# Will this change to a Trainium2 kernel pass its check?

The kernel runs 3 model parts in a row (w2v, aftf, olmo1) on the 8 cores of one Trainium2 chip. It is written with Tile and Bass and kept as a source tree under src/, which a build step joins into one file. The check builds it, runs it in the instruction-level simulator with the race detector on, and compares the outputs with a reference. The source before the change passes.

## The change

~~~diff
--- a/src/aftf/mlp.py
+++ /dev/null
@@ -1,28 +0,0 @@
-from src.aftf import config as c
-from src.common.kit import ACT, P
-from src.common.matmul import accumulate
-def swap_in(k):
-    h = k.sb("a_h2")
-    k.exchange.swap(h[:, 1].rearrange("p a j -> p (a j)"), h[:, 0].rearrange("p a j -> p (a j)"), h[:])
-def up(k, f, ring):
-    x, w, bias = k.sb("a_h2"), k.stream.get(f"a_up{f // 4}"), k.params["aftf"].col(k, "aftf_b_mup")
-    ps, at = ring.next()[:, 0, : 2 * c.OWN], f % 4 * P
-    accumulate(k, ps, [(w[:, a, at : at + P], x[:, :, a, :]) for a in range(8)])
-    hid = k.sb("a_hid")[:, f].rearrange("p s j -> p (s j)")
-    k.nc.scalar.activation(hid, ps, ACT.Gelu_apprx_tanh, bias=bias[:, f : f + 1])
-    if f % 4 == 3:
-        k.stream.free(f"a_up{f // 4}")
-def down(k, f, acc):
-    w, hid = k.stream.get(f"a_down{f // 4}"), k.sb("a_hid")[:, f].rearrange("p s j -> p (s j)")
-    for d in range(8):
-        acc.add(k, d, w[:, f % 4, d * P : d * P + P], hid, last=f == c.TILES - 1)
-    if f % 4 == 3:
-        k.stream.free(f"a_down{f // 4}")
-def swap_out(k, acc):
-    away, back = k.sb("a_away"), k.sb("a_back")
-    beside = acc.rows[:, :, :, c.OWN :]
-    k.nc.vector.tensor_copy(acc.like(away[:]), beside)
-    k.exchange.swap(back[:].rearrange("p a j -> p (a j)"), away[:].rearrange("p a j -> p (a j)"), back[:])
-def add_back(k, acc):
-    acc.add_columns(k, k.sb("a_back"))
-
--- a/src/aftf/outproj.py
+++ b/src/aftf/outproj.py
@@ -15,7 +15,7 @@
             acc.add(k, d, w[:, r % 4, d * 128 : d * 128 + 128], k.sb("a_mixed")[:, r, :], last=r == 7)
     k.stream.free("a_o0", "a_o1")
 def norm(k, acc, banks, idle):
-    t, out = k.params["aftf"], k.sb("a_h2")[:, 0]
+    t, out = k.params["aftf"], k.sb("a_mlp_h")[:, 0]
     gain, bias = t.col(k, "aftf_g_m"), t.col(k, "aftf_b_m")
     column_norm(k, "a_ln", acc.all, out, c.EPS, banks, like=acc.like, gain=gain, bias=bias, idle=idle)
     acc.add_bias(k, "aftf_b_mdown")
--- a/src/aftf/plan.py
+++ b/src/aftf/plan.py
@@ -1,4 +1,5 @@
 from src.aftf import config as c
+from src.common import mlp
 from src.common.arena import Region
 from src.common.kit import BF16, F32, P
 from src.common.norm import column_work
@@ -29,22 +30,16 @@
         r("a_mix", (P, 8, n), BF16, MIX, OUT),
         r("a_mix_own", (P, 8, n), BF16, c.OPENED, OUT),
         r("a_mixed", (P, 8, n), BF16, OUT, OUT),
-        r("a_h2", (P, 2, 8, n), BF16, OUT, 99),
-        r("a_hid", (P, c.TILES, 2, n), BF16, MLP, MLP),
-        r("a_away", (P, 8, n), BF16, MLP, HAND),
-        r("a_back", (P, 8, n), BF16, OUT, 99),
+        *mlp.regions("a_mlp", n, c.TILES, (OUT, HAND), (MLP, HAND)),
         r("y1T", (P, 8, n), BF16, HAND, 24),
         r("y1_rows", (P, c.WIDTH), BF16, HAND, 24),
     ]
 def loads(ins):
     cols = lambda name: ins[name].rearrange("(a p) f -> p a f", p=P)
-    four, eight = [P, 4, 1024], [P, 8, 512]
+    four = [P, 4, 1024]
     out = []
     for x in "kvqo":
         w = cols("aftf_w_" + x)
         out += [Load(f"a_{x}{i}", tuple(four), [(0, four, w[:, 4 * i : 4 * i + 4, :])]) for i in range(2)]
-    up, down = cols("aftf_w_mup"), cols("aftf_w_mdown")
-    out += [Load(f"a_up{i}", tuple(eight), [(0, eight, up[:, :, 512 * i : 512 * i + 512])]) for i in range(4)]
-    out += [Load(f"a_down{i}", tuple(four), [(0, four, down[:, 4 * i : 4 * i + 4, :])]) for i in range(4)]
-    return out
+    return out + mlp.loads("a", ins["aftf_w_mup"], ins["aftf_w_mdown"])
 
--- a/src/common/matmul.py
+++ b/src/common/matmul.py
@@ -7,7 +7,7 @@
         each, pitch = 8 // tile.shape[1], pitch or n
         self.n, self.each, self.begun = n, each, set()
         self.rows = tile[:, :, : each * pitch].rearrange("p b (e t) -> p b e t", e=each)
-        self.all = self.rows[:, :, :, :n]
+        self.all, self.beside = self.rows[:, :, :, :n], self.rows[:, :, :, n:]
     def like(self, ap):
         return ap.rearrange("p (b e) t -> p b e t", e=self.each)
     def add(self, k, i, stationary, moving, last=False):
--- a/src/common/mlp.py
+++ b/src/common/mlp.py
@@ -1,32 +1,55 @@
-from src.common.kit import ACT, P
+from src.common.arena import Region
+from src.common.kit import ACT, BF16, P
 from src.common.matmul import accumulate
 from src.common.stream import Load
 BLOCK = 512
-BLOCKS = 8
-def mlp_loads(tag, w_up, w_down):
+def loads(tag, w_up, w_down):
     up = w_up.rearrange("(a p) f -> p a f", p=P)
     down = w_down.rearrange("(a p) f -> p a f", p=P)
-    ups = [(f"{tag}_up{b}", [P, 8, BLOCK], up[:, :, b * BLOCK : b * BLOCK + BLOCK]) for b in range(BLOCKS)]
-    downs = [(f"{tag}_down{b}", [P, 4, 1024], down[:, 4 * b : 4 * b + 4, :]) for b in range(BLOCKS)]
-    return [Load(name, tuple(shape), [(0, shape, source)]) for name, shape, source in ups + downs]
-class Mlp:
-    def __init__(self, k, tag, x, hid, b_up, acc, ring, frees):
-        self.k, self.tag, self.x, self.hid, self.b_up, self.acc, self.ring = k, tag, x, hid, b_up, acc, ring
-        self.frees = frees
-    def up(self, f):
-        k, n, at, name = self.k, self.x.shape[2], f % 4 * P, f"{self.tag}_up{f // 4}"
-        w, ps = k.stream.get(name), self.ring.next()[:, 0, :n]
-        accumulate(k, ps, [(w[:, a, at : at + P], self.x[:, a, :]) for a in range(8)])
-        k.nc.scalar.activation(self.hid[:, f, :], ps, ACT.Gelu_apprx_tanh, bias=self.b_up[:, f : f + 1])
+    blocks = range(w_up.shape[1] // BLOCK)
+    out = [(f"{tag}_up{b}", [P, 8, BLOCK], up[:, :, b * BLOCK : b * BLOCK + BLOCK]) for b in blocks]
+    out += [(f"{tag}_down{b}", [P, 4, 1024], down[:, 4 * b : 4 * b + 4, :]) for b in blocks]
+    return [Load(name, tuple(shape), [(0, shape, source)]) for name, shape, source in out]
+def regions(name, n, tiles, opened, work):
+    return [
+        Region(name + "_h", (P, 2, 8, n), BF16, *opened),
+        Region(name + "_back", (P, 8, n), BF16, *opened),
+        Region(name + "_hid", (P, tiles, 2, n), BF16, *work),
+        Region(name + "_away", (P, 8, n), BF16, *work),
+    ]
+class PairMlp:
+    def __init__(self, k, name, tag, b_up, frees=True):
+        self.k, self.name, self.tag, self.b_up, self.frees = k, name, tag, b_up, frees
+        self.h, self.hid = k.sb(name + "_h"), k.sb(name + "_hid")
+        self.tiles, self.n = self.hid.shape[1], self.hid.shape[3]
+    def swap_in(self):
+        flat = lambda side: self.h[:, side].rearrange("p a j -> p (a j)")
+        self.k.exchange.swap(flat(1), flat(0), self.h[:])
+    def up(self, f, ring):
+        k, at, name = self.k, f % 4 * P, f"{self.tag}_up{f // 4}"
+        w, ps = k.stream.get(name), ring.next()[:, 0, : 2 * self.n]
+        accumulate(k, ps, [(w[:, a, at : at + P], self.h[:, :, a, :]) for a in range(8)])
+        out = self.hid[:, f].rearrange("p s j -> p (s j)")
+        k.nc.scalar.activation(out, ps, ACT.Gelu_apprx_tanh, bias=self.b_up[:, f : f + 1])
         if self.frees and f % 4 == 3:
             k.stream.free(name)
-    def down(self, f):
+    def down(self, f, acc, side=None):
         k, name = self.k, f"{self.tag}_down{f // 4}"
-        w = k.stream.get(name)
+        w, hid = k.stream.get(name), self.hid[:, f]
+        moving = hid.rearrange("p s j -> p (s j)") if side is None else hid[:, side, :]
         for d in range(8):
-            self.acc.add(k, d, w[:, f % 4, d * P : d * P + P], self.hid[:, f, :], last=f == 31)
-        if self.frees and f % 4 == 3:
+            acc.add(k, d, w[:, f % 4, d * P : d * P + P], moving, last=f == self.tiles - 1)
+        if self.frees and f % 4 == 3 and side != 1:
             k.stream.free(name)
-    def calls(self):
-        return [lambda f=f: self.up(f) for f in range(32)] + [lambda f=f: self.down(f) for f in range(32)]
+    def swap_out(self, partial, like):
+        away, back = self.k.sb(self.name + "_away"), self.k.sb(self.name + "_back")
+        self.k.nc.vector.tensor_copy(like(away[:]), partial)
+        flat = lambda tile: tile[:].rearrange("p a j -> p (a j)")
+        self.k.exchange.swap(flat(back), flat(away), back[:])
+    def add_back(self, acc):
+        acc.add_columns(self.k, self.k.sb(self.name + "_back"))
+    def ups(self, ring):
+        return [lambda f=f: self.up(f, ring) for f in range(self.tiles)]
+    def downs(self, acc, side=None):
+        return [lambda f=f: self.down(f, acc, side) for f in range(self.tiles)]
 
--- a/src/main.py
+++ b/src/main.py
@@ -11,8 +11,8 @@
 from src.olmo1 import plan as olmo1_plan
 from src.w2v import config as wc
 from src.w2v import plan as w2v_plan
-BEHIND = {"heads": "w_down1", "values": "a_o1", "mixed": "a_up1", "normed": "o_gate3"}
-SLOTS = [(0, 99)] * 17 + [(4, 11)] * 4
+BEHIND = {"heads": "a_k1", "mixed": "a_up1", "normed": "o_gate3"}
+SLOTS = [(0, 99)] * 17
 SBUF_BYTES = 207 * 1024
 def input_shard_spec():
     return wc.SPLIT | ac.SPLIT | oc.SPLIT
--- a/src/schedule.py
+++ b/src/schedule.py
@@ -1,18 +1,18 @@
 from src.aftf import enter as a_enter
 from src.aftf import handover as a_hand
 from src.aftf import mix as a_mix
-from src.aftf import mlp as a_mlp
 from src.aftf import near
 from src.aftf import outproj as a_out
-from src.aftf import config as ac
 from src.common import consts, exchange, params
 from src.common.arena import BankRing
-from src.common.mlp import Mlp
+from src.common.matmul import Columns
+from src.common.mlp import PairMlp
 from src.common.norm import ROOT_SET
 from src.common.order import Filler
 from src.common.warm import warm
 from src.olmo1 import down, enter as o_enter, fold, gateup, reduce
 from src.olmo1 import config as oc
+from src.w2v import config as c_w
 from src.w2v import handover, load, norm_in, outproj, pipeline
 GELU_SET, EXP_SET, SILU_SET = "gelu_apprx_tanh_and_others", "exp_and_others", "silu_and_others"
 def run(k):
@@ -20,10 +20,11 @@
     with exchange.opened(k, ["mix_own"], 2):
         first(k)
         attention(k, ring)
-    with exchange.opened(k, ["a_k_all", "a_v_all", "a_mix_own"], 4, [k.images[0][:, :]]):
+    received = ["w_a_h", "w_a_back", "w_b_h", "w_b_back", "a_k_all", "a_v_all", "a_mix_own"]
+    with exchange.opened(k, received, 8, [k.images[0][:, :]]):
         late = w2v(k, ring)
         acc = aftf_mix(k, ring, late)
-    with exchange.opened(k, ["a_h2", "a_back", "o_n_all", "o_recv"], 14, [image[:, :] for image in k.images]):
+    with exchange.opened(k, ["a_mlp_h", "a_mlp_back", "o_n_all", "o_recv"], 14, [image[:, :] for image in k.images]):
         olmo1(k, ring, aftf_mlp(k, ring, acc, late))
 def first(k):
     nc = k.nc
@@ -49,64 +50,76 @@
     norm_in.turn_own(k, ring((0, 1)))
     for i, name in enumerate(("w2v", "aftf", "olmo1")):
         k.params[name].turn(k, 2 + i)
-    accs = {"a": outproj.begin(k, "a", k.arena.bank(5)), "b": outproj.begin(k, "b", k.arena.bank(6, 2))}
+    accs = {"a": outproj.begin(k, "a", k.arena.bank(4, 2), pitch=128), "b": outproj.begin(k, "b", k.arena.bank(6, 2))}
     for part in "ab":
         outproj.project(k, part, accs[part], 0)
     warm(k, 2, 6)
     outproj.project(k, "a", accs["a"], 1)
     between = Filler([lambda: outproj.project(k, "b", accs["b"], 1), lambda: warm(k, 2, 5), lambda: warm(k, 2, 6)])
-    outproj.norm(k, "a", accs["a"], ring((3, 4)), on_act=True, idle=lambda: between.take(1))
+    outproj.norm(k, "a", accs["a"], ring((3, 1)), on_act=True, idle=lambda: between.take(1))
     k.stream.free("w_o0", "w_o1")
     k.nc.scalar.preload_act_table_set(GELU_SET)
     b_up = k.params["w2v"].col(k, "w2v_b_up")
-    part_a = Filler(Mlp(k, "w", k.sb("h2T_a"), k.sb("hidT_a"), b_up, accs["a"], ring((0, 1, 2)), frees=False).calls())
-    outproj.norm(k, "b", accs["b"], ring((3, 4)), on_act=False, idle=lambda: part_a.take(8))
-    k.stream.add_late()
-    part_a.take(4)
-    near.turn(k, ring((3, 4)))
+    parts = {part: PairMlp(k, f"w_{part}", "w", b_up, frees=part == "b") for part in "ab"}
+    parts["a"].swap_in()
+    accs["a"].add_bias(k, "w2v_b_down")
+    warm(k, 2, 8)
+    part_a = Filler(parts["a"].ups(ring((0, 1, 2))))
+    outproj.norm(k, "b", accs["b"], ring((3,)), on_act=False, idle=lambda: part_a.take(5))
+    k.nc.scalar.copy(accs["b"].like(k.sb("r1_b")[:]), accs["b"].all)
+    parts["b"].swap_in()
+    near.turn(k, ring((0, 2)))
+    part_a.add(parts["a"].downs(accs["a"]))
     part_a.take()
+    parts["a"].swap_out(accs["a"].beside, accs["a"].like)
+    acc_b = [Columns(k.arena.bank(6, 2), c_w.PARTS["b"][0]) for _ in range(2)]
+    ups, downs = Filler(parts["b"].ups(ring((2, 3)))), Filler(parts["b"].downs(acc_b[1], 1))
+    ups.take(5)
+    parts["a"].add_back(accs["a"])
     handover.columns(k, accs["a"], k.sb("a_in")[:])
-    part_b = Mlp(k, "w", k.sb("h2T_b"), k.sb("hidT_b"), b_up, accs["b"], ring((3, 4)), frees=True).calls()
+    def turn_back():
+        parts["b"].swap_out(acc_b[1].all, acc_b[1].like)
+        acc_b[0].add_bias(k, "w2v_b_down")
     def finish():
-        handover.columns(k, accs["b"], k.sb("y0T_b")[:])
+        parts["b"].add_back(acc_b[0])
+        handover.columns(k, acc_b[0], k.sb("y0T_b")[:], k.sb("r1_b")[:])
         handover.rows(k, "b", k.sb("y0T_b"), ring((3,)))
-    return Filler(part_b[:32]), Filler(part_b[32:]), finish
+    downs.add([turn_back, *parts["b"].downs(acc_b[0], 0), finish])
+    return ups, downs
 def aftf_mix(k, ring, late):
-    ups, downs, _ = late
-    rows = Filler([lambda: handover.rows(k, "a", k.sb("a_in"), ring((2,))), lambda: handover.send(k, "a"), lambda: None])
-    a_enter.norm(k, ring((0, 1)), idle=lambda: (ups.take(4), rows.take(1)))
+    ups, downs = late
+    rows = Filler([lambda: handover.rows(k, "a", k.sb("a_in"), ring((4,))), lambda: handover.send(k, "a"), lambda: None])
+    a_enter.norm(k, ring((0, 1)), idle=lambda: (ups.take(3), rows.take(1)))
     a_enter.send(k, "k", k.arena.bank(0))
-    a_enter.send(k, "v", k.arena.bank(1), "values")
-    ups.take(10)
+    a_enter.send(k, "v", k.arena.bank(1))
+    ups.take()
     k.nc.scalar.preload_act_table_set(EXP_SET)
     acc = a_out.begin(k, k.arena.bank(0, 2))
     a_mix.heavy(k)
     downs.take(6)
-    a_mix.turn(k, ring((5, 2)))
-    downs.take(2)
-    a_mix.weigh(k, ring((5, 2)))
+    a_mix.turn(k, ring((4, 5)))
+    downs.take(3)
+    a_mix.weigh(k, ring((4, 5)))
     Filler(a_enter.query_calls(k, k.arena.bank(2))).take()
     k.nc.scalar.preload_act_table_set(GELU_SET)
-    downs.take(6)
+    downs.take(8)
     return acc
 def aftf_mlp(k, ring, acc, late):
-    ups, downs, finish = late
+    _, downs = late
     a_out.project(k, acc)
-    a_out.norm(k, acc, ring((2, 5)), idle=lambda: ups.take(4))
-    a_mlp.swap_in(k)
-    ups.take()
+    a_out.norm(k, acc, ring((2, 5)), idle=lambda: downs.take(2))
+    pair = PairMlp(k, "a_mlp", "a", k.params["aftf"].col(k, "aftf_b_mup"))
+    pair.swap_in()
     downs.take(9)
-    mlp_ring = ring((2, 5, 3))
-    for f in range(ac.TILES):
-        a_mlp.up(k, f, mlp_ring)
+    for call in pair.ups(ring((2, 5, 4))):
+        call()
     folds = Filler(fold.calls(k, "o_gate0", "o_up0", "o_gate1", "o_up1"))
-    for f in range(ac.TILES):
-        a_mlp.down(k, f, acc)
+    for call in pair.downs(acc):
+        call()
         folds.take(1)
-    a_mlp.swap_out(k, acc)
+    pair.swap_out(acc.beside, acc.like)
     downs.take()
-    finish()
-    a_mlp.add_back(k, acc)
+    pair.add_back(acc)
     a_hand.columns(k, acc)
     return folds
 def olmo1(k, ring, folds):
--- a/src/w2v/config.py
+++ b/src/w2v/config.py
@@ -12,8 +12,11 @@
     "b": (96, ((0, 0, 40, 0), (1, 0, 40, 40), (1, 64, 80, 80)), 64),
 }
 OWN = 160
+HIDDEN = INNER // 2
+INNER_TILES = HIDDEN // 128
 SPLIT = {name: (None, ("core_b", "hbm")) for name in ("w2v_w_q", "w2v_w_k", "w2v_w_v")}
 SPLIT |= {name: (("core_b", "hbm"),) for name in ("w2v_b_q", "w2v_b_k", "w2v_b_v")}
+SPLIT |= {"w2v_w_up": (None, "hbm"), "w2v_b_up": ("hbm",), "w2v_w_down": ("hbm", None)}
 FIRST_VECTORS = [("w2v_g_a", WIDTH), ("w2v_b_a", WIDTH), ("w2v_b_q", 256), ("w2v_b_k", 256)]
-VECTORS = [("w2v_g_m", WIDTH), ("w2v_b_m", WIDTH), ("w2v_b_up", INNER)]
+VECTORS = [("w2v_g_m", WIDTH), ("w2v_b_m", WIDTH), ("w2v_b_up", HIDDEN)]
 
--- a/src/w2v/handover.py
+++ b/src/w2v/handover.py
@@ -1,7 +1,10 @@
-from src.common.kit import BF16, P
+from src.common.kit import ALU, BF16, P
 from src.w2v import config as c
-def columns(k, acc, out):
-    k.nc.vector.tensor_copy(acc.like(out), acc.all)
+def columns(k, acc, out, residual=None):
+    if residual is None:
+        k.nc.vector.tensor_copy(acc.like(out), acc.all)
+    else:
+        k.nc.vector.tensor_tensor(acc.like(out), acc.all, acc.like(residual), op=ALU.add)
 def rows(k, part, y, ring):
     n, ps = c.PARTS[part][0], ring.next(BF16)
     for a in range(8):
--- a/src/w2v/outproj.py
+++ b/src/w2v/outproj.py
@@ -1,8 +1,8 @@
 from src.common.matmul import Columns
 from src.common.norm import column_norm
 from src.w2v import config as c
-def begin(k, part, tile):
-    acc = Columns(tile, c.PARTS[part][0])
+def begin(k, part, tile, pitch=None):
+    acc = Columns(tile, c.PARTS[part][0], pitch)
     acc.add_bias(k, "w2v_b_o")
     acc.add_columns(k, k.sb(f"xT_{part}"))
     return acc
@@ -19,8 +19,7 @@
 def norm(k, part, acc, banks, on_act, idle=None):
     t = k.params["w2v"]
     column_norm(
-        k, f"w_ln_{part}", acc.all, k.sb(f"h2T_{part}")[:], c.EPS, banks, like=acc.like,
+        k, f"w_ln_{part}", acc.all, k.sb(f"w_{part}_h")[:, 0], c.EPS, banks, like=acc.like,
         gain=t.col(k, "w2v_g_m"), bias=t.col(k, "w2v_b_m"), on_act=on_act, idle=idle,
     )
-    acc.add_bias(k, "w2v_b_down")
 
--- a/src/w2v/plan.py
+++ b/src/w2v/plan.py
@@ -1,12 +1,12 @@
+from src.common import mlp
 from src.common.arena import Region
 from src.common.kit import BF16, F32, P
-from src.common.mlp import mlp_loads
 from src.common.norm import column_work
 from src.common.stream import Load
 from src.w2v import config as c
 LOAD, NORM, ATTN, OUT, MLP, HAND = range(6)
 LATE = 15
-LAST, ROWS = {"a": MLP, "b": LATE}, {"a": 10, "b": LATE}
+WORK, LAST, ROWS = {"a": OUT, "b": MLP}, {"a": MLP, "b": LATE}, {"a": 10, "b": LATE}
 def regions():
     r = Region
     parts = []
@@ -15,8 +15,7 @@
             r(f"xT_{part}", (P, 8, n), BF16, OUT, OUT),
             r(f"mix_{part}", (P, c.PAIRS, 4, n), BF16, OUT, OUT),
             *column_work(f"w_ln_{part}", n, (OUT, OUT)),
-            r(f"h2T_{part}", (P, 8, n), BF16, OUT, LAST[part]),
-            r(f"hidT_{part}", (P, 32, n), BF16, MLP, LAST[part]),
+            *mlp.regions(f"w_{part}", n, c.INNER_TILES, (OUT, LAST[part]), (WORK[part], LAST[part])),
             r(f"y0_rows_{part}", (P, c.WIDTH), BF16, ROWS[part], 20),
         ]
     return parts + [
@@ -35,6 +34,7 @@
         *(r(f"mix_rows{i}", (P, c.TILES, P), BF16, ATTN, ATTN) for i in range(2)),
         r("mixT", (P, c.PAIRS, c.HALF), BF16, ATTN, OUT),
         r("mix_own", (P, c.PAIRS, 8, c.OWN_HALF), BF16, LOAD, OUT),
+        r("r1_b", (P, 8, c.PARTS["b"][0]), F32, OUT, LATE),
         r("y0T_b", (P, 8, c.PARTS["b"][0]), BF16, LATE, LATE),
     ]
 def loads(ins):
@@ -44,5 +44,5 @@
     v = Load("w_v", tuple(half), [(0, half, cols("w2v_w_v"))])
     out = cols("w2v_w_o")
     o = [Load(f"w_o{i}", (P, 4, 1024), [(0, [P, 4, 1024], out[:, 4 * i : 4 * i + 4, :])]) for i in range(2)]
-    return [qk, v, *o, *mlp_loads("w", ins["w2v_w_up"], ins["w2v_w_down"])]
+    return [qk, v, *o, *mlp.loads("w", ins["w2v_w_up"], ins["w2v_w_down"])]
 
~~~

## Review

The change replaces the w2v MLP with a pairwise split one, drops four late weight slots and moves PSUM banks. How does src/common/exchange.py count its semaphores, order its sends and treat the list of received tiles and the number passed to opened?

~~~text
$ cat -n src/common/exchange.py | sed -n '1,52p'
1	from contextlib import contextmanager
2	from concourse import mybir
3	from concourse.libnrt import PhysicalAddress, get_dma_mask_from_physical, logical_to_physical_core_id
4	from src.common.kit import CORES
5	ARMS = 256
6	GROUP = [list(range(CORES))]
7	@contextmanager
8	def opened(k, regions, exchanges, others=()):
9	    outs = [k.sb(name)[:] for name in regions] + list(others)
10	    with k.tc.collective(replica_groups=GROUP, shared_outs=outs, sems=exchanges) as cc:
11	        k.exchange = Exchange(k, cc)
12	        yield
13	class Exchange:
14	    def __init__(self, k, cc):
15	        self.k, self.cc, self.sems = k, cc, list(cc.sems)
16	    def gather(self, dst, src, pattern, name=None):
17	        self._broadcast(dst, src, name, repeat=pattern)
18	    def scatter(self, dst, src, pattern, name=None):
19	        self._broadcast(dst, src, name, rearrange=pattern)
20	    def _broadcast(self, dst, src, name, **how):
21	        sem = self.sems.pop(0)
22	        inc = self.cc.remote_dma_broadcast_einops(dst, src, remote_sem=sem, **how)
23	        self.cc.wait_inc(sem, inc, acquire=[dst, *self.k.stream.waiting(name)])
24	        self.k.stream.pass_exchange(name)
25	    def to_rank0(self, moves, whole):
26	        sem = self.sems.pop(0)
27	        for arm in self.k.tc.SwitchCoreId([mybir.EngineType.Pool], n=ARMS):
28	            physical = self._chip_of(arm)
29	            engines = [get_dma_mask_from_physical(core, physical[0]) for core in physical]
30	            rank, target = arm.logical % CORES, PhysicalAddress.from_phys(physical[0])
31	            for slots, src in moves:
32	                self.cc.remote_dma(
33	                    slots[rank], src, remote_sem=sem, pid=target.pnc, routing_id=target.rid, dma_engine_mask=engines[rank]
34	                )
35	            if rank == 0:
36	                self.cc.wait_inc(sem, len(moves) * sum(mask.bit_count() for mask in engines), acquire=[whole])
37	    def store(self, i, *part):
38	        queue, part = self.k.nc.sync, part or (slice(None), slice(None))
39	        queue.dma_start(out=self.k.outs[i][part], in_=self.k.images[i][part], cond=self.k.rank_on(queue) < 1)
40	    def swap(self, dst, src, whole):
41	        sem, count = self.sems.pop(0), 0
42	        for arm in self.k.tc.SwitchCoreId([mybir.EngineType.Pool], n=ARMS):
43	            physical, rank = self._chip_of(arm), arm.logical % CORES
44	            target = PhysicalAddress.from_phys(physical[rank ^ 1])
45	            engines = get_dma_mask_from_physical(arm.pa.phys, target.phys)
46	            count = engines.bit_count()
47	            self.cc.remote_dma(dst, src, remote_sem=sem, pid=target.pnc, routing_id=target.rid, dma_engine_mask=engines)
48	        self.cc.wait_inc(sem, count, acquire=[whole])
49	    @staticmethod
50	    def _chip_of(arm):
51	        first, node = arm.logical - arm.logical % CORES, arm.pa.node_id & 1
52	        return [logical_to_physical_core_id(first + r, node, trn_type="TRN2") for r in range(CORES)]
~~~

How does the arena, src/common/arena.py, place regions and banks, and what does it do when two lifetimes overlap or space runs short?

~~~text
$ cat -n src/common/arena.py | sed -n '1,75p'
1	import random
2	from dataclasses import dataclass
3	from src.common.kit import F32, P
4	BANK = 2048
5	BANKS = 8
6	_GRAIN = 64
7	@dataclass(frozen=True)
8	class Region:
9	    name: str
10	    shape: tuple
11	    dtype: object
12	    first: int
13	    last: int
14	    @property
15	    def bytes(self):
16	        size = 2 if self.dtype.name == "bfloat16" else 4
17	        for n in self.shape[1:]:
18	            size *= n
19	        return -(-size // _GRAIN) * _GRAIN
20	def _first_fit(order):
21	    placed, at = [], {}
22	    for r in order:
23	        start = 0
24	        for low, high, first, last in placed:
25	            if first <= r.last and r.first <= last:
26	                if start + r.bytes <= low:
27	                    break
28	                start = max(start, high)
29	        at[r.name] = start
30	        placed.append((start, start + r.bytes, r.first, r.last))
31	        placed.sort()
32	    return at, max(high for _, high, _, _ in placed)
33	def plan_offsets(regions, limit):
34	    dice, best = random.Random(1), None
35	    for attempt in range(400):
36	        spread = attempt and 1.5
37	        order = sorted(regions, key=lambda r: (r.last - r.first < 90, -r.bytes * (1 + spread * dice.random()), r.first))
38	        at, top = _first_fit(order)
39	        if top <= limit:
40	            return at
41	        best = min(best or top, top)
42	    live = {s: sum(r.bytes for r in regions if r.first <= s <= r.last) for s in range(100)}
43	    full = sorted(live, key=live.get)[-1]
44	    raise AssertionError(f"arena: the best plan takes {best} of {limit} bytes; stage {full} alone holds {live[full]}")
45	class Arena:
46	    def __init__(self, tc, stack, regions, limit):
47	        names = [r.name for r in regions]
48	        assert len(set(names)) == len(names), "arena: a name is taken twice"
49	        self.regions = {r.name: r for r in regions}
50	        self.offsets = plan_offsets(regions, limit)
51	        self.sbuf = stack.enter_context(tc.sbuf_pool(name="arena", bufs=1))
52	        self.psum = stack.enter_context(tc.psum_pool(name="banks", bufs=1))
53	        self.tiles = {}
54	    @property
55	    def top(self):
56	        return max(self.offsets[r.name] + r.bytes for r in self.regions.values())
57	    def tile(self, name):
58	        if name not in self.tiles:
59	            r = self.regions[name]
60	            self.tiles[name] = self.sbuf.tile(list(r.shape), r.dtype, offset=self.offsets[name], tag=name, name=name)
61	        return self.tiles[name]
62	    def fresh(self, name, tag):
63	        r = self.regions[name]
64	        return self.sbuf.tile(list(r.shape), r.dtype, offset=self.offsets[name], tag=tag, name=tag)
65	    def bank(self, first, count=1, dtype=F32):
66	        per = BANK // (2 if dtype.name == "bfloat16" else 4)
67	        tag = f"bank{first}x{count}_{dtype.name}"
68	        return self.psum.tile([P, count, per], dtype, offset=first * BANK, tag=tag, name=tag)
69	class BankRing:
70	    def __init__(self, arena, starts, count=1, dtype=F32):
71	        self.arena, self.starts, self.count, self.dtype, self.turn = arena, starts, count, dtype, 0
72	    def next(self, dtype=None):
73	        first = self.starts[self.turn % len(self.starts)]
74	        self.turn += 1
75	        return self.arena.bank(first, self.count, dtype or self.dtype)
~~~

The change drops add_late and four slots. In src/common/stream.py, how are slots handed to loads, when are they freed, and what waits for a slot?

~~~text
$ cat -n src/common/stream.py | sed -n '1,68p'
1	from dataclasses import dataclass
2	from src.common.arena import Region
3	from src.common.kit import BF16, P
4	SLOT = 4096
5	IN_FLIGHT = 4
6	@dataclass
7	class Load:
8	    name: str
9	    shape: tuple
10	    pieces: list
11	    behind: str = None
12	class Stream:
13	    def __init__(self, k, loads, lives):
14	        self.k, self.loads, self.begun, self.held, self.slot_of = k, loads, 0, {}, {}
15	        self.empty, self.arrived, self.tiles = [i for i, (first, _) in enumerate(lives) if not first], {None}, {}
16	        self.late = [i for i in range(len(lives)) if i not in self.empty]
17	        self.once = set(self.late)
18	        self.sems = [k.tc.alloc_semaphore(f"loaded{i}") for i in range(IN_FLIGHT)]
19	    @staticmethod
20	    def regions(lives):
21	        return [Region(f"slot{i}", (P, SLOT), BF16, *life) for i, life in enumerate(lives)]
22	    def start(self):
23	        while self.empty and self.begun < len(self.loads) and self.loads[self.begun].behind in self.arrived:
24	            self._begin()
25	    def add_late(self):
26	        self.empty, self.late = self.empty + self.late, []
27	        self.start()
28	    def get(self, name):
29	        return self.held[name]
30	    def free(self, *names):
31	        for name in names:
32	            del self.held[name]
33	            if self.slot_of[name] not in self.once:
34	                self.empty.append(self.slot_of[name])
35	        self.start()
36	    def waiting(self, exchange):
37	        waits = self.empty and self.begun < len(self.loads) and self.loads[self.begun].behind == exchange
38	        return [self._tile(self.begun, self.empty[0])[:]] if exchange and waits else []
39	    def pass_exchange(self, exchange):
40	        self.arrived.add(exchange)
41	        self.start()
42	    def _tile(self, n, slot):
43	        if n not in self.tiles:
44	            self.tiles[n] = self.k.arena.fresh(f"slot{slot}", f"slot{slot}")
45	        return self.tiles[n]
46	    def _begin(self):
47	        slot, load = self.empty.pop(0), self.loads[self.begun]
48	        tile, sem = self._tile(self.begun, slot), self.sems[self.begun % IN_FLIGHT]
49	        with self.k.tc.tile_critical(name=f"load_{load.name}", done={(sem, 16 * len(load.pieces)): [tile]}):
50	            for offset, shape, source in load.pieces:
51	                out = _view(tile[:, offset : offset + _size(shape)], shape)
52	                self.k.nc.sync.dma_start(out=out, in_=source).then_inc(sem, 16)
53	        self.held[load.name] = _view(tile[:, : _size(load.shape)], load.shape)
54	        self.slot_of[load.name] = slot
55	        self.begun += 1
56	def _size(shape):
57	    size = 1
58	    for n in shape[1:]:
59	        size *= n
60	    return size
61	def _view(flat, shape):
62	    return flat if len(shape) == 2 else flat.rearrange("p (a b) -> p a b", a=shape[1])
63	def mark(loads, **first):
64	    behind = None
65	    for load in loads:
66	        behind = next((exchange for exchange, name in first.items() if name == load.name), behind)
67	        load.behind = behind
68	    return loads
~~~

Hazards: acc_b[0] and acc_b[1] take the banks of bank(6, 2) twice; received tiles now end before stage 99; the filler downs crosses an exchange end. arena.py lines 65-68 allocate a fresh pool tile for each bank call under one tag, and stream.py lines 22-31 start loads in list order. What do Columns and accumulate do with start flags, pitch and the begun set?

~~~text
$ cat -n src/common/matmul.py | sed -n '1,26p'
1	from src.common.params import ROWS
2	def accumulate(k, out, pairs):
3	    for i, (stationary, moving) in enumerate(pairs):
4	        k.nc.tensor.matmul(out, lhsT=stationary, rhs=moving, start=i == 0, stop=i == len(pairs) - 1)
5	class Columns:
6	    def __init__(self, tile, n, pitch=None):
7	        each, pitch = 8 // tile.shape[1], pitch or n
8	        self.n, self.each, self.begun = n, each, set()
9	        self.rows = tile[:, :, : each * pitch].rearrange("p b (e t) -> p b e t", e=each)
10	        self.all = self.rows[:, :, :, :n]
11	    def like(self, ap):
12	        return ap.rearrange("p (b e) t -> p b e t", e=self.each)
13	    def add(self, k, i, stationary, moving, last=False):
14	        bank, width = i // self.each, moving.free_size()
15	        k.nc.tensor.matmul(
16	            self.rows[:, bank, i % self.each, :width], lhsT=stationary, rhs=moving,
17	            start=bank not in self.begun, stop=last, skip_group_check=True,
18	        )
19	        self.begun.add(bank)
20	    def add_bias(self, k, vector):
21	        at = slice(ROWS[vector], ROWS[vector] + 1)
22	        for i in range(8):
23	            self.add(k, i, k.sb("bias_rows")[at, 128 * i : 128 * i + 128], k.sb("ones")[at, : self.n])
24	    def add_columns(self, k, columns):
25	        for i in range(8):
26	            self.add(k, i, k.sb("identity")[:], columns[:, i, :])
~~~

arena.py lines 65-68 pass a tag and an offset to the pool's tile call, so Tile decides what a second tile over the same bytes means. The meaning of two live tiles over one bank is open. Which lines in docs treat tile releases and shared outputs of a collective?

~~~text
$ grep -rnE 'shared_outs|overlap|same (slot|bytes|offset|tag)|releas' docs
(library or docs, not printed)
~~~

Which regions does the aftf plan hold at which stages, so that the new lives of a_mlp_h and a_mlp_back can be set against them?

~~~text
$ cat -n src/aftf/plan.py | sed -n '1,49p'
1	from src.aftf import config as c
2	from src.common.arena import Region
3	from src.common.kit import BF16, F32, P
4	from src.common.norm import column_work
5	from src.common.stream import Load
6	LOAD, NEAR = 0, 4
7	ENTER, PROJECT, MIX, OUT, MLP, HAND = range(10, 16)
8	def regions():
9	    r, n = Region, c.OWN
10	    return [
11	        r("pos", (P, 4, 512), BF16, LOAD, NEAR),
12	        r("mask", (P, 4, 512), BF16, LOAD, NEAR),
13	        r("pos_max", (P, 4), F32, LOAD, NEAR),
14	        r("nearT", (P, 4, 512), BF16, NEAR, MIX),
15	        r("a_in", (P, 8, n), BF16, 4, 20),
16	        *column_work("a_ln", n, (ENTER, MLP)),
17	        r("a_h", (P, 8, n), BF16, ENTER, OUT),
18	        r("a_k", (P, 8, n), F32, PROJECT, MIX),
19	        r("a_v", (P, 8, n), BF16, PROJECT, MIX),
20	        r("a_q", (P, 8, n), F32, PROJECT, OUT),
21	        r("a_half_b_q", (P, 8), F32, PROJECT, OUT),
22	        r("a_k_all", (P, 8, n), F32, c.OPENED, MIX),
23	        r("a_v_all", (P, 8, n), BF16, c.OPENED, MIX),
24	        r("a_top", (P, 3), F32, MIX, MIX),
25	        r("a_heavyT", (P, 512), BF16, MIX, MIX),
26	        r("a_hvT", (P, 512), BF16, MIX, MIX),
27	        r("a_heavy_rows", (P, 4, 256), BF16, MIX, MIX),
28	        r("a_inv", (P, 512), F32, MIX, MIX),
29	        r("a_mix", (P, 8, n), BF16, MIX, OUT),
30	        r("a_mix_own", (P, 8, n), BF16, c.OPENED, OUT),
31	        r("a_mixed", (P, 8, n), BF16, OUT, OUT),
32	        r("a_h2", (P, 2, 8, n), BF16, OUT, 99),
33	        r("a_hid", (P, c.TILES, 2, n), BF16, MLP, MLP),
34	        r("a_away", (P, 8, n), BF16, MLP, HAND),
35	        r("a_back", (P, 8, n), BF16, OUT, 99),
36	        r("y1T", (P, 8, n), BF16, HAND, 24),
37	        r("y1_rows", (P, c.WIDTH), BF16, HAND, 24),
38	    ]
39	def loads(ins):
40	    cols = lambda name: ins[name].rearrange("(a p) f -> p a f", p=P)
41	    four, eight = [P, 4, 1024], [P, 8, 512]
42	    out = []
43	    for x in "kvqo":
44	        w = cols("aftf_w_" + x)
45	        out += [Load(f"a_{x}{i}", tuple(four), [(0, four, w[:, 4 * i : 4 * i + 4, :])]) for i in range(2)]
46	    up, down = cols("aftf_w_mup"), cols("aftf_w_mdown")
47	    out += [Load(f"a_up{i}", tuple(eight), [(0, eight, up[:, :, 512 * i : 512 * i + 512])]) for i in range(4)]
48	    out += [Load(f"a_down{i}", tuple(four), [(0, four, down[:, 4 * i : 4 * i + 4, :])]) for i in range(4)]
49	    return out
~~~

Norm b now gets ring((3,)), one bank. How many banks does column_norm hold live together, what is column_work, and how often does it call idle?

~~~text
$ cat -n src/common/norm.py | sed -n '1,78p'
1	from src.common.consts import EPSILON
2	from src.common.arena import Region
3	from src.common.kit import ACT, ALU, BF16, F32, I32, P
4	from src.common.matmul import accumulate
5	ROOT_SET = "natural_log_exp_and_others"
6	ROOT_MAGIC, ROOT_STEP, ROOT_SCALE = 0x5F1FFFF9, 2.38924456, -0.703952253
7	def inverse_root(k, out, var, eps):
8	    k.nc.scalar.activation(out, var, ACT.Ln, bias=k.sb(EPSILON[eps])[:])
9	    k.nc.scalar.activation(out, out, ACT.Exp, scale=-0.5)
10	def inverse_root_dve(k, y, var, eps, work):
11	    (v, t), nc = work, k.nc
12	    nc.vector.tensor_scalar(v, var, eps, None, op0=ALU.add)
13	    guess = y.bitcast(I32)
14	    nc.vector.tensor_scalar(guess, v.bitcast(I32), 1, -1, op0=ALU.logical_shift_right, op1=ALU.bitwise_xor)
15	    nc.vector.tensor_scalar_add_int(guess, guess, ROOT_MAGIC + 1)
16	    for factor, summand in ((None, -ROOT_STEP), (-0.5 * ROOT_SCALE**2, 1.5)):
17	        nc.vector.tensor_tensor(t, y, y, op=ALU.mult)
18	        if factor is None:
19	            nc.vector.tensor_tensor(t, t, v, op=ALU.mult)
20	        else:
21	            nc.vector.scalar_tensor_tensor(t, v, factor, t, op0=ALU.mult, op1=ALU.mult)
22	        nc.vector.scalar_tensor_tensor(y, t, summand, y, op0=ALU.add, op1=ALU.mult)
23	def row_stats(k, x, stats):
24	    rows = x.shape[0]
25	    for half in range(2):
26	        k.nc.vector.bn_stats(stats[:rows, half, :], x[:, half * 512 : half * 512 + 512])
27	    k.nc.vector.bn_aggr(stats[:rows, 2, 0:2], stats[:rows, 0:2, :])
28	def row_norm(k, x, eps, stats, on_act):
29	    nc, rows = k.nc, x.shape[0]
30	    mean, var, scale, shift = stats[:rows, 2, 0:1], stats[:rows, 2, 1:2], stats[:rows, 3, 0:1], stats[:rows, 3, 1:2]
31	    inverse_root(k, scale, var, eps)
32	    nc.vector.scalar_tensor_tensor(shift, mean, -1.0, scale, op0=ALU.mult, op1=ALU.mult)
33	    if on_act:
34	        nc.scalar.activation(x, x, ACT.Identity, bias=shift, scale=scale)
35	    else:
36	        nc.vector.tensor_scalar(x, x, scale, shift, op0=ALU.mult, op1=ALU.add)
37	def column_work(tag, n, life):
38	    return [
39	        Region(tag + "_b", (P, 8, n), BF16, *life),
40	        Region(tag + "_cen", (P, 8, n), F32, *life),
41	        Region(tag + "_gained", (P, 8, n), F32, *life),
42	        Region(tag + "_sq", (P, 8, n), BF16, *life),
43	        Region(tag + "_rstd", (P, 3, n), F32, *life),
44	    ]
45	def column_norm(k, tag, x, out, eps, banks, copy=None, like=lambda ap: ap, gain=None, bias=None, on_act=False, idle=None):
46	    nc, n, idle = k.nc, out.shape[2], idle or (lambda: None)
47	    cen, gained, sq, roots = (k.sb(f"{tag}_{part}")[:] for part in ("cen", "gained", "sq", "rstd"))
48	    rstd, full = roots[:, 0, :], [P, 8, n]
49	    ones, shape = k.sb("mean_of_1024"), list(x.shape)
50	    wide = lambda ap: (ap.unsqueeze(1) if len(shape) == 3 else ap.unsqueeze(1).unsqueeze(1)).to_broadcast(shape)
51	    in_psum = copy is None
52	    if in_psum:
53	        copy = k.sb(tag + "_b")[:]
54	        nc.scalar.copy(like(copy), x)
55	    idle()
56	    mean = banks.next()[:, 0, :n]
57	    accumulate(k, mean, [(ones[:], copy[:, i, :]) for i in range(8)])
58	    idle()
59	    if in_psum:
60	        nc.vector.tensor_copy(rstd, mean)
61	        mean = rstd
62	    nc.vector.tensor_tensor(like(cen), x, wide(mean), op=ALU.subtract)
63	    nc.scalar.activation(sq, cen, ACT.Square)
64	    if gain is not None:
65	        nc.vector.tensor_tensor(gained, cen, gain.unsqueeze(2).to_broadcast(full), op=ALU.mult)
66	        cen = gained
67	    var = banks.next()[:, 0, :n]
68	    accumulate(k, var, [(ones[:], sq[:, i, :]) for i in range(8)])
69	    idle()
70	    if on_act:
71	        inverse_root(k, rstd, var, eps)
72	    else:
73	        inverse_root_dve(k, rstd, var, eps, (roots[:, 1, :], roots[:, 2, :]))
74	    spread = rstd.unsqueeze(1).to_broadcast(full)
75	    target = out if bias is None else cen
76	    nc.vector.scalar_tensor_tensor(target, cen, 1.0 if on_act else ROOT_SCALE, spread, op0=ALU.mult, op1=ALU.mult)
77	    if bias is not None:
78	        nc.vector.tensor_tensor(out, cen, bias.unsqueeze(2).to_broadcast(full), op=ALU.add)
~~~

norm.py lines 56-67 copy mean out before banks.next gives var, so one bank serves; idle runs three times. aftf/plan.py line 7 and the diff show that the hidden tile a_mlp_hid now lives through HAND, stage 15, beside the w_b tiles. Which other w2v regions are live at stages 3, 4 and 15?

~~~text
$ cat -n src/w2v/plan.py | sed -n '1,47p'
1	from src.common.arena import Region
2	from src.common.kit import BF16, F32, P
3	from src.common.mlp import mlp_loads
4	from src.common.norm import column_work
5	from src.common.stream import Load
6	from src.w2v import config as c
7	LOAD, NORM, ATTN, OUT, MLP, HAND = range(6)
8	LATE = 15
9	LAST, ROWS = {"a": MLP, "b": LATE}, {"a": 10, "b": LATE}
10	def regions():
11	    r = Region
12	    parts = []
13	    for part, (n, _, _) in c.PARTS.items():
14	        parts += [
15	            r(f"xT_{part}", (P, 8, n), BF16, OUT, OUT),
16	            r(f"mix_{part}", (P, c.PAIRS, 4, n), BF16, OUT, OUT),
17	            *column_work(f"w_ln_{part}", n, (OUT, OUT)),
18	            r(f"h2T_{part}", (P, 8, n), BF16, OUT, LAST[part]),
19	            r(f"hidT_{part}", (P, 32, n), BF16, MLP, LAST[part]),
20	            r(f"y0_rows_{part}", (P, c.WIDTH), BF16, ROWS[part], 20),
21	        ]
22	    return parts + [
23	        r("x_seg", (P, c.TILES, c.WIDTH), BF16, LOAD, NORM),
24	        r("x_own", (P, 2, c.WIDTH), BF16, LOAD, OUT),
25	        r("row_stats", (P, c.TILES, 4, 6), F32, NORM, NORM),
26	        r("hT", (P, 8, c.HALF), BF16, NORM, ATTN),
27	        r("b_v_wide", (P, 256), BF16, LOAD, ATTN),
28	        r("qT", (P, c.PAIRS, c.HALF), BF16, NORM, ATTN),
29	        r("kT", (P, c.PAIRS, c.HALF), BF16, NORM, ATTN),
30	        r("values", (P, c.TILES, c.HEADS, c.HEAD), BF16, ATTN, ATTN),
31	        r("neg_max", (P, c.HEADS * c.TILES), F32, ATTN, ATTN),
32	        r("sums", (P, c.HEADS * c.TILES), F32, ATTN, ATTN),
33	        *(r(f"weights{i}", (P, c.HALF), BF16, ATTN, ATTN) for i in range(4)),
34	        *(r(f"pT{i}", (P, c.TILES, c.HALF), BF16, ATTN, ATTN) for i in range(2)),
35	        *(r(f"mix_rows{i}", (P, c.TILES, P), BF16, ATTN, ATTN) for i in range(2)),
36	        r("mixT", (P, c.PAIRS, c.HALF), BF16, ATTN, OUT),
37	        r("mix_own", (P, c.PAIRS, 8, c.OWN_HALF), BF16, LOAD, OUT),
38	        r("y0T_b", (P, 8, c.PARTS["b"][0]), BF16, LATE, LATE),
39	    ]
40	def loads(ins):
41	    cols = lambda name: ins[name].rearrange("(a p) f -> p a f", p=P)
42	    half = [P, 8, 256]
43	    qk = Load("w_qk", (P, 2, 8 * 256), [(0, half, cols("w2v_w_q")), (2048, half, cols("w2v_w_k"))])
44	    v = Load("w_v", tuple(half), [(0, half, cols("w2v_w_v"))])
45	    out = cols("w2v_w_o")
46	    o = [Load(f"w_o{i}", (P, 4, 1024), [(0, [P, 4, 1024], out[:, 4 * i : 4 * i + 4, :])]) for i in range(2)]
47	    return [qk, v, *o, *mlp_loads("w", ins["w2v_w_up"], ins["w2v_w_down"])]
~~~

The aftf plan uses c.OWN, c.TILES and c.OPENED without showing them. What are their values, and along which axis are the aftf MLP weights split over the cores?

~~~text
$ cat -n src/aftf/config.py | sed -n '1,12p'
1	TOKENS, WIDTH, INNER = 512, 1024, 4096
2	OWN = 64
3	HIDDEN = INNER // 2
4	TILES = HIDDEN // 128
5	EPS = 1e-05
6	OPENED = 3
7	ALL = ("core_a", "core_b", "hbm")
8	SPLIT = {"aftf_b_k": (ALL,), "aftf_b_v": (ALL,), "aftf_b_mup": ("hbm",), "aftf_w_mup": (None, "hbm"), "aftf_w_mdown": ("hbm", None)}
9	VECTORS = [
10	    ("aftf_g_a", WIDTH), ("aftf_b_a", WIDTH), ("aftf_b_q", WIDTH), ("aftf_b_k", 128), ("aftf_b_v", 128),
11	    ("aftf_g_m", WIDTH), ("aftf_b_m", WIDTH), ("aftf_b_mup", HIDDEN),
12	]
~~~

The new exchange 2 asks for 8 semaphores and drops the name values from a send. Which lines of src call an exchange, an arena bank or a Columns, so that the count and the banks can be summed?

~~~text
$ grep -rnE 'exchange\.(swap|gather|scatter|to_rank0)|\.bank\(|Columns\(|def (take|add|send|turn|weigh|heavy)\(|values' src
src/olmo1/down.py:15:    k.exchange.scatter(k.sb("o_recv")[:, i], src, "R (S a) f n -> S (a f) R n")
src/olmo1/reduce.py:9:def send(k, i):
src/olmo1/reduce.py:12:    k.exchange.to_rank0([([image[core, t, h] for core in range(8)], k.sb("y2")[:, i, :])], k.images[2][:, :])
src/olmo1/enter.py:8:    k.exchange.gather(k.sb("o_n_all")[:], k.sb("o_n")[:], "R p a j -> S p R a j", "normed")
src/main.py:14:BEHIND = {"heads": "w_down1", "values": "a_o1", "mixed": "a_up1", "normed": "o_gate3"}
src/main.py:24:    for table in k.params.values():
src/schedule.py:52:    accs = {"a": outproj.begin(k, "a", k.arena.bank(5)), "b": outproj.begin(k, "b", k.arena.bank(6, 2))}
src/schedule.py:78:    a_enter.send(k, "k", k.arena.bank(0))
src/schedule.py:79:    a_enter.send(k, "v", k.arena.bank(1), "values")
src/schedule.py:82:    acc = a_out.begin(k, k.arena.bank(0, 2))
src/schedule.py:88:    Filler(a_enter.query_calls(k, k.arena.bank(2))).take()
src/common/params.py:29:    def turn(self, k, bank):
src/common/params.py:30:        rows, ps = k.sb(self.name + "_rows"), k.arena.bank(bank, dtype=BF16)
src/common/warm.py:2:    out = k.arena.bank(bank)[:, 0, :width]
src/common/arena.py:56:        return max(self.offsets[r.name] + r.bytes for r in self.regions.values())
src/common/arena.py:75:        return self.arena.bank(first, self.count, dtype or self.dtype)
src/common/order.py:18:    def add(self, calls):
src/common/order.py:20:    def take(self, count=None):
src/common/consts.py:12:        *(Region(name, (P, 1), F32, *ALWAYS) for name in EPSILON.values()),
src/common/matmul.py:13:    def add(self, k, i, stationary, moving, last=False):
src/aftf/mix.py:3:def heavy(k):
src/aftf/mix.py:14:def turn(k, ring):
src/aftf/mix.py:23:def weigh(k, ring):
src/aftf/mix.py:31:    k.exchange.scatter(k.sb("a_mix_own")[:], mix, "R p S j -> S p R j", "mixed")
src/aftf/handover.py:10:def send(k):
src/aftf/handover.py:12:    k.exchange.to_rank0([([image[core] for core in range(8)], k.sb("y1_rows")[: c.OWN])], k.images[1][:, :])
src/aftf/near.py:20:def turn(k, ring):
src/aftf/mlp.py:6:    k.exchange.swap(h[:, 1].rearrange("p a j -> p (a j)"), h[:, 0].rearrange("p a j -> p (a j)"), h[:])
src/aftf/mlp.py:25:    k.exchange.swap(back[:].rearrange("p a j -> p (a j)"), away[:].rearrange("p a j -> p (a j)"), back[:])
src/aftf/enter.py:12:def send(k, which, bank, name=None):
src/aftf/enter.py:19:    k.exchange.scatter(k.sb(f"a_{which}_all")[:], out, "R p S j -> S p R j", name)
src/aftf/outproj.py:6:    acc = Columns(tile, c.OWN, pitch=2 * c.OWN)
src/build.py:68:        self.imports = list(dict.fromkeys([m for m, _, _ in self.names.values()] + list(self.modules.values())))
src/build.py:170:    for m in LOADED.values():
src/w2v/handover.py:10:def send(k, part):
src/w2v/handover.py:16:    k.exchange.to_rank0(moves, k.images[0][:, :])
src/w2v/norm_in.py:8:def turn(k, i, banks):
src/w2v/attn.py:16:def turn(k, weights, i, pT, ring):
src/w2v/attn.py:22:    nc, v = k.nc, k.sb("values")
src/w2v/attn.py:44:    k.exchange.scatter(k.sb("mix_own")[:, pair], mixT.rearrange("p (c t) -> p c t", c=8), "R p S t -> S p R t", "heads" if pair else None)
(46 lines in all)
~~~

The diff and the list together give exchange 2 its eight users: two swaps in, two swaps out, two enter sends, the scatter of mix and handover.send. The grep of docs pointed to docs/trainium-docs/programming-models/02-tile.md for tiles placed by offset. Which lines of the Tile page tie a tag's slot to the order of allocation, first writes or last uses?

~~~text
$ grep -rnE 'first write|last use|allocat|rotat|Deadlock|[Ee]mpty|slic' docs/trainium-docs/programming-models/02-tile.md
(library or docs, not printed)
~~~

The swap out of part b must fall inside exchange 2, which rests on 6 plus 3 plus 8 items. Does Filler.take take exactly its count, in the order added?

~~~text
$ cat -n src/common/order.py | sed -n '1,24p'
1	class Delayed:
2	    def __init__(self):
3	        self.step, self.calls = 0, []
4	    def after(self, steps, call):
5	        self.calls.append((self.step + steps, call))
6	    def next(self):
7	        self.step += 1
8	        due = [call for step, call in self.calls if step <= self.step]
9	        self.calls = [(step, call) for step, call in self.calls if step > self.step]
10	        for call in due:
11	            call()
12	    def finish(self):
13	        while self.calls:
14	            self.next()
15	class Filler:
16	    def __init__(self, calls=()):
17	        self.calls = list(calls)
18	    def add(self, calls):
19	        self.calls += calls
20	    def take(self, count=None):
21	        count = len(self.calls) if count is None else count
22	        for call in self.calls[:count]:
23	            call()
24	        del self.calls[:count]
~~~

Filler.take runs its count in order, or what is left if fewer remain, order.py lines 20-24, so item 17, turn_back, runs inside exchange 2; the empty slice that matmul.py makes without a pitch is not settled. Will the check pass the changed kernel?

## Verdict

1. The change splits the w2v MLP over core pairs, swapping inputs and partial sums.
2. Collective: exchange 2 has four swaps, two enter sends, the mix scatter and handover.send, 8 for 8 semaphores; each pops its own (exchange.py 21, 26, 41). The swap out of b is item 17 of downs, and 6+3+8=17 are taken in exchange 2 (order.py 20-24).
3. PSUM: norm b on one bank copies mean out (norm.py 60) before var is written (67-68). Part a uses pitch 128, twice its 64 columns, as the aftf accumulator does (outproj.py 6). acc_b[1] is used before acc_b[0] on bank(6, 2); likely no cycle follows.
4. SBUF: 17 slots of 8192 bytes leave room at stages 3 and 15; a fit is likely, not computed in full. Received w2v tiles open at stage 3 like a_k_all.
5. Stream: part a frees nothing, b frees ups and, on side 0, downs; a_k1 waits for heads, attn.py 44.
6. Values: bias and residual enter once; r1_b keeps the residual of b; the hbm axis matches aftf/config.py 8.
7. Open: the empty slice beside where pitch equals n (refusal possible), and whether closing a collective uses its shared tiles. Neither was settled by the lines read; both are weighed as likely harmless.

Forecast: passes.

## The check

~~~text
tile_stack_w2v_aftf_olmo1.py: 37 modules, 1267 lines
Relative error of output 0 in the simulator: 3.336e-03
Relative error of output 1 in the simulator: 4.501e-03
Relative error of output 2 in the simulator: 5.542e-03
1 passed
~~~

## What the pass rests on

The check passed with relative errors 3.336e-03, 4.501e-03 and 5.542e-03, so the empty slice and acc_b[1] before acc_b[0] did no harm. The two accumulators of part b are two Columns objects on one pair of banks. Which lines of the changed schedule use acc_b or part b's tiles?

~~~text
$ grep -rnE 'acc_b|r1_b|y0T_b|skip_group_check|begun' src
src/schedule.py:69:    k.nc.scalar.copy(accs["b"].like(k.sb("r1_b")[:]), accs["b"].all)
src/schedule.py:75:    acc_b = [Columns(k.arena.bank(6, 2), c_w.PARTS["b"][0]) for _ in range(2)]
src/schedule.py:76:    ups, downs = Filler(parts["b"].ups(ring((2, 3)))), Filler(parts["b"].downs(acc_b[1], 1))
src/schedule.py:81:        parts["b"].swap_out(acc_b[1].all, acc_b[1].like)
src/schedule.py:82:        acc_b[0].add_bias(k, "w2v_b_down")
src/schedule.py:84:        parts["b"].add_back(acc_b[0])
src/schedule.py:85:        handover.columns(k, acc_b[0], k.sb("y0T_b")[:], k.sb("r1_b")[:])
src/schedule.py:86:        handover.rows(k, "b", k.sb("y0T_b"), ring((3,)))
src/schedule.py:87:    downs.add([turn_back, *parts["b"].downs(acc_b[0], 0), finish])
src/common/stream.py:14:        self.k, self.loads, self.begun, self.held, self.slot_of = k, loads, 0, {}, {}
src/common/stream.py:23:        while self.empty and self.begun < len(self.loads) and self.loads[self.begun].behind in self.arrived:
src/common/stream.py:37:        waits = self.empty and self.begun < len(self.loads) and self.loads[self.begun].behind == exchange
src/common/stream.py:38:        return [self._tile(self.begun, self.empty[0])[:]] if exchange and waits else []
src/common/stream.py:47:        slot, load = self.empty.pop(0), self.loads[self.begun]
src/common/stream.py:48:        tile, sem = self._tile(self.begun, slot), self.sems[self.begun % IN_FLIGHT]
src/common/stream.py:55:        self.begun += 1
src/common/matmul.py:8:        self.n, self.each, self.begun = n, each, set()
src/common/matmul.py:17:            start=bank not in self.begun, stop=last, skip_group_check=True,
src/common/matmul.py:19:        self.begun.add(bank)
src/build.py:179:    order, begun = [], set()
src/build.py:182:        begun.add(name)
src/build.py:185:            if x not in begun and (x in m.strong or not any(needs(x, y, set()) for y in begun - set(order))):
src/build.py:190:        if name not in begun:
src/w2v/plan.py:37:        r("r1_b", (P, 8, c.PARTS["b"][0]), F32, OUT, LATE),
src/w2v/plan.py:38:        r("y0T_b", (P, 8, c.PARTS["b"][0]), BF16, LATE, LATE),
~~~

Do the lines of check.log show the tolerance?

~~~text
$ grep -rnE 'rel|toler|error|passed|atol|rtol' check.log
(not printed)
~~~

matmul.py lines 13-19 set start from the begun set of each Columns. handover.py takes part b from an accumulator and adds a residual. Which output rows does part b reach?

~~~text
$ cat -n src/w2v/handover.py | sed -n '1,19p'
1	from src.common.kit import ALU, BF16, P
2	from src.w2v import config as c
3	def columns(k, acc, out, residual=None):
4	    if residual is None:
5	        k.nc.vector.tensor_copy(acc.like(out), acc.all)
6	    else:
7	        k.nc.vector.tensor_tensor(acc.like(out), acc.all, acc.like(residual), op=ALU.add)
8	def rows(k, part, y, ring):
9	    n, ps = c.PARTS[part][0], ring.next(BF16)
10	    for a in range(8):
11	        k.nc.tensor.transpose(ps[:n, 0, a * P : a * P + P], y[:, a, :], k.sb("identity")[:])
12	    k.nc.scalar.copy(k.sb(f"y0_rows_{part}")[:n, :], ps[:n, 0, :])
13	def send(k, part):
14	    image = k.images[0][:, :].rearrange("(s j c o) d -> s o c j d", s=2, j=40, c=8)
15	    rows, moves = k.sb(f"y0_rows_{part}"), []
16	    for s, low, high, at in c.PARTS[part][1]:
17	        places = image[s, low // 40, :, low % 40 : low % 40 + high - low, :]
18	        moves.append(([places[core] for core in range(8)], rows[at : at + high - low]))
19	    k.exchange.to_rank0(moves, k.images[0][:, :])
~~~

handover.py lines 8-19 send part b to image 0 and schedule.py lines 75-87 use acc_b[1] for the partner's columns, then acc_b[0] for the own ones. If both names meant one accumulator object, would the check find wrong values?

Part b sums the partner's 96 columns and then the own 96 columns in the same two banks. Two separate Columns objects, each with an empty begun set (matmul.py line 8), give the second sum start=True on its first matmul of each bank, in add_bias (schedule.py line 82). With one shared object, begun already holds both banks, so that matmul accumulates. The partner's partial sum then stays in the own columns. The run should end, with wrong values in output 0.

~~~diff
--- a/src/schedule.py
+++ b/src/schedule.py
@@ -72,7 +72,7 @@
     part_a.add(parts["a"].downs(accs["a"]))
     part_a.take()
     parts["a"].swap_out(accs["a"].beside, accs["a"].like)
-    acc_b = [Columns(k.arena.bank(6, 2), c_w.PARTS["b"][0]) for _ in range(2)]
+    acc_b = [Columns(k.arena.bank(6, 2), c_w.PARTS["b"][0])] * 2
     ups, downs = Filler(parts["b"].ups(ring((2, 3)))), Filler(parts["b"].downs(acc_b[1], 1))
     ups.take(5)
     parts["a"].add_back(accs["a"])
~~~

Wrong values are likely: the kernel should build and run to the end without a race, output 0 should miss the reference by far more than 3.336e-03, and outputs 1 and 2 likely keep 4.501e-03 and 5.542e-03.

~~~text
tile_stack_w2v_aftf_olmo1.py: 37 modules, 1267 lines
Relative error of output 0 in the simulator: 2.830e-01
Relative error of output 1 in the simulator: 4.501e-03
Relative error of output 2 in the simulator: 5.542e-03
E   AssertionError: relative error 2.830237e-01 > 2e-2 in output 0
E   assert 0.28302372265220577 < 0.02
1 failed
~~~

## Why

In src/schedule.py, the MLP of part b builds two Columns objects on bank(6, 2): acc_b[1] sums the partner's columns, and turn_back copies them out before acc_b[0] starts the own ones. Each object has its own begun set (src/common/matmul.py), so the first matmul of acc_b[0] in each bank carries start=True. With one shared object, output 0 missed by 2.830e-01 against a limit of 2e-2, while outputs 1 and 2 kept their errors. That try merged the two tiles as well as the two begun sets; the start flag is read from the code. No run isolates the swap waits, the eight semaphores of exchange 2 or the SBUF lives.

In these runs, part b's second sum, over the same columns of the same banks as an unrelated first one, held with a Columns object of its own and failed with the first one's.

Read before the verdict: src/common/exchange.py:1-52, src/common/arena.py:1-75, src/common/stream.py:1-68, src/common/matmul.py:1-26, src/aftf/plan.py:1-49, src/common/norm.py:1-78, src/w2v/plan.py:1-47, src/aftf/config.py:1-12, src/common/order.py:1-24.
